# Will this change to a Trainium2 kernel pass its check?

The kernel runs 3 model parts in a row (ast, sdxl, stablelm) on the 8 cores of one Trainium2 chip. It is written with Tile and Bass and kept as a source tree under src/, which a build step joins into one file. The check builds it, runs it in the instruction-level simulator with the race detector on, and compares the outputs with a reference. The source before the change passes.

## The change

~~~diff
--- a/src/ast/attention.py
+++ b/src/ast/attention.py
@@ -3,10 +3,12 @@
 from src.common.mlp import Norm, share
 from src.common.qkv import GROUPS, Split, kqv
 from src.common.residual import project
-def qkv(k, p, i, x, pieces, filler):
+def qkv(k, p, i, x, pieces, filler, after_share=None):
     cols = p.cols
-    norm = Norm(CHUNKS, EPS, lambda c: cols.get(("g_a", i), c), lambda c: cols.get(("b_a", i), c), on_act=2, groups=GROUPS)
-    share(k, p, norm, x, pieces, filler, buffer=p.hTq)
+    g, b = (lambda c, key=key: p.early.get((key, i), c) for key in ("g_a", "b_a"))
+    share(k, p, Norm(CHUNKS, EPS, g, b, on_act=2, groups=GROUPS), x, pieces, filler, buffer=p.hTq)
+    if after_share:
+        after_share()
     k.warm(5, k.arena.banks[5])
     for tally, mark in p.h_ready:
         tally.wait(k.nc.tensor, mark)
@@ -17,7 +19,7 @@
     k.loaded(f"b_o{i}", nc.vector)
     m = k.dve.tick(nc.vector.tensor_tensor(p.xb[:, :WIDTH], p.x[:, :WIDTH], p.wide_of("b_o", i), op=ALU.add))
     tally, mark = p.got["mix"]
-    k.stream.window((60, 61)[i], (tally, mark))
+    k.stream.window((40, 38)[i], (tally, mark))
     tally.wait(nc.tensor, mark)
     return project(k, p, f"ast{i}_o", p.mix_in, CHUNKS, PIECES, k.arena.banks[0:2], m)
 
--- a/src/ast/layer.py
+++ b/src/ast/layer.py
@@ -5,27 +5,35 @@
 from src.common.consts import clear_qk, zero_row
 from src.common.dims import CORES, OWN
 from src.sdxl import memory
-def run(k, p, warm, constants, sdxl):
+def run(k, p, warm, more_loads, stages, sdxl):
     nc = k.nc
-    clear_qk(k, p.Q, p.K, p.V)
     loaded = k.loaded("x", nc.vector)
     pieces = [(0, 384, *loaded), (384, WIDTH, *loaded)]
-    k.warm(14, k.arena.banks[5])
-    p.cols.turn(k.arena.banks[0])
+    k.warm(8, k.arena.banks[5])
+    p.early.turn(k.arena.banks[0])
+    def first_steps():
+        p.cols.turn(k.arena.banks[6])
+        clear_qk(k, p.Q, p.K, p.V)
+        p.x_mark = k.dve.tick(nc.vector.tensor_copy(p.x[:, :WIDTH], p.x_in[:]))
     for i in range(LAYERS):
         x = p.x_in if i == 0 else p.x
         p.ones = zero_row(k, p.Q) if i else 0
-        qkv(k, p, i, x, pieces, warm)
         if i == 0:
-            p.x_mark = k.dve.tick(nc.vector.tensor_copy(p.x[:, :WIDTH], p.x_in[:]))
+            qkv(k, p, i, x, pieces, warm, first_steps)
+        else:
+            qkv(k, p, i, x, pieces, lambda: (memory.turn(k, sdxl), k.warm(5, k.arena.banks[5])))
         v_bias = lambda u, i=i: p.cols.by_layer("b_v", i, u // 2)
-        attend(k, p, HEADS, window=(31, 31)[i], before=constants if i == 1 else None, v_bias=v_bias)
+        attend(k, p, HEADS, window=(31, 31)[i], v_bias=v_bias)
         if i == 0:
-            p.more_loads()
+            more_loads()
         pieces = out(k, p, i)
         if i == 1:
             sdxl.load_wide(k, ("b_o",))
-        pieces = mlp(k, p, i, pieces, i == LAYERS - 1, warm, (lambda: memory.send(k, sdxl)) if i == 1 else None)
+        if i == 0:
+            pieces = mlp(k, p, i, pieces, False, warm)
+        else:
+            between = {4 * (n + 1): stage for n, stage in enumerate(stages)}
+            pieces = mlp(k, p, i, pieces, True, lambda: memory.keys_values(k, sdxl), lambda: memory.send(k, sdxl), between)
     return pieces
 def gather(k, p, y0_all):
     k.dve.wait(k.nc.gpsimd, p.x_mark)
--- a/src/ast/mlp.py
+++ b/src/ast/mlp.py
@@ -1,7 +1,7 @@
 from src.ast.config import CHUNKS, EPS, OWN_BLOCKS, PIECES
 from src.common.dims import ALU, OWN
 from src.common.mlp import Mlp, Norm, biased, hidden, share
-def mlp(k, p, i, pieces, last, filler, after_share=None):
+def mlp(k, p, i, pieces, last, filler, after_share=None, between={}):
     cols = p.cols
     norm = Norm(CHUNKS, EPS, lambda c: cols.get(("g_m", i), c), lambda c: cols.get(("b_m", i), c), on_act=2, groups=(((0,), None), ((1,), "pair")))
     c = Mlp(
@@ -19,7 +19,7 @@
     if after_share:
         after_share()
     xb_mark = biased(k, p, c)
-    hidden(k, p, c)
+    hidden(k, p, c, between)
     sibling(k, p, i)
     return own(k, p, i, xb_mark, p.y0 if last else p.x)
 def product(k, p, i, group, bank, at, cols, stop):
--- a/src/ast/plan.py
+++ b/src/ast/plan.py
@@ -5,15 +5,19 @@
 from src.common.dims import BF16, DIE, F32, HEAD, OWN, P, UNIT
 from src.common.stream import Entry, Side, rows
 from src.common.tally import Slot
-COLUMN_KEYS = ("g_a", "b_a", "g_m", "b_m", "b_up")
+EARLY_KEYS = ("g_a", "b_a")
+COLUMN_KEYS = ("g_m", "b_m", "b_up")
 WIDE_KEYS = ("b_o", "b_down")
 OWN_HEADS = HEADS.units * HEAD
+def early_columns(k):
+    parts = [(key, k.ins[f"ast_{key}"].rearrange("l n -> (l n)")) for key in EARLY_KEYS]
+    return Columns(k, "ast_early", KEPT + KEPT_PLAN["cols"][0], parts, SHARED + SHARED_PLAN["scratch"][0])
 def columns(k):
     parts = [(key, k.ins[f"ast_{key}"].rearrange("l n -> (l n)")) for key in COLUMN_KEYS]
     b_k, b_q, b_v = (k.ins[f"ast_b_{key}"] for key in "kqv")
     parts.append(("b_kq", [(0, 0, b_k[:, 0:P]), (2, 0, b_k[:, P:]), (2, HEAD, b_q[:, :HEAD]), (4, 0, b_q[:, HEAD:])]))
     parts.append(("b_v", [(0, 0, b_v[:, 0:P]), (2, 0, b_v[:, P:]), (2, HEAD, b_v[:, :HEAD])]))
-    return Columns(k, "ast", KEPT + KEPT_PLAN["cols"][0], parts, SHARED + SHARED_PLAN["scratch"][0])
+    return Columns(k, "ast", KEPT + KEPT_PLAN["cols"][0] + 96, parts, SHARED + SHARED_PLAN["scratch"][0] + 256)
 def weights(k):
     out = []
     for i in range(LAYERS):
@@ -47,7 +51,7 @@
         self.part = a.shared("ast_part", [OWN, WIDTH], BF16)
         self.sums_in = a.shared("ast_sums", [OWN, WIDTH], BF16)
         self.got = {}
-        self.cols = columns(k)
+        self.early, self.cols = early_columns(k), columns(k)
     def wide_of(self, key, layer, cols=WIDTH):
         return self.wide[:, WIDE_KEYS.index(key) * 2 + layer, :cols]
     def load_wide(self, k, i, keys=WIDE_KEYS):
--- a/src/common/consts.py
+++ b/src/common/consts.py
@@ -1,4 +1,4 @@
-from src.common.dims import ACTF, ALU, BF16, F32, P
+from src.common.dims import ACTF, ALU, BF16, F32, HEAD, P
 def identity(k):
     nc, ident = k.nc, k.ident
     m = k.pool.tick(nc.gpsimd.memset(ident[:], 1.0))
@@ -57,7 +57,7 @@
     nc = k.nc
     k.dve.tick(nc.vector.memset(Q[64:P], 0.0))
     k.dve.tick(nc.vector.memset(K[64:P], 0.0))
-    k.dve.tick(nc.vector.memset(V[:, 0], 1.0))
+    k.dve.tick(nc.vector.memset(V[:, 0, :, :, HEAD:], 1.0))
     k.dve.wait(nc.scalar, k.dve.at)
     k.act.tick(nc.scalar.activation(K[64:65], K[64:65], ACTF.Copy, scale=0.0, bias=1.0))
 def zero_row(k, Q):
--- a/src/common/mlp.py
+++ b/src/common/mlp.py
@@ -33,7 +33,7 @@
 def biased(k, p, c):
     k.loaded(c.wide[0], k.nc.vector)
     return k.dve.tick(k.nc.vector.tensor_tensor(p.xb[:, : c.width], p.x[:, : c.width], c.wide[1], op=ALU.add))
-def hidden(k, p, c):
+def hidden(k, p, c, between={}):
     nc, banks = k.nc, k.arena.banks
     unit = 0
     k.warm(5, banks[5])
@@ -49,6 +49,8 @@
         n = len(slots)
         cols = slice(slots[0] * OWN, (slots[-1] + 1) * OWN)
         for m in range(c.blocks):
+            if unit in between:
+                between[unit]()
             out = p.hid[:, m, cols]
             for i, name in enumerate(names):
                 bank = banks[(len(names) * unit + i) % 6]
--- a/src/schedule.py
+++ b/src/schedule.py
@@ -22,10 +22,11 @@
     a = ast_plan.Plan(k)
     s = sdxl_plan.Plan(k, a)
     q = lm_plan.Plan(k, s)
-    with section(k, "ast"):
+    with section(k, "ast_sdxl", apart=(y0_all,), late=lambda: hand_over(k, y0_all, "y0", ranks=(0,))):
         k.stream.add(stream_order(k, a, s, q))
+        k.stream.window(9)
+        a.early.load(nc.scalar)
         a.cols.load(nc.scalar)
-        k.stream.window(17)
         q.load_table(k)
         k.start_warm()
         identity(k)
@@ -33,23 +34,16 @@
         memory.constants(k, s)
         def warm():
             k.warm(10, k.arena.banks[5])
-        def constants():
-            memory.turn(k, s)
-            s.cols.turn(k.arena.banks[5])
-            lm_plan.constants(k, q, *k.arena.banks[4:6])
-            memory.keys_values(k, s)
         def more_loads():
             s.cols.load(nc.sync)
             q.cols.load(nc.sync)
             q.load_angles(k)
-        a.more_loads = more_loads
-        pieces = ast.run(k, a, warm, constants, s)
-    with section(k, "sdxl_attention", apart=(y0_all,), late=lambda: hand_over(k, y0_all, "y0", ranks=(0,))):
-        pieces = sdxl.attention(k, s, a.y0, pieces, a.x_mark, lambda: ast.gather(k, a, y0_all))
+        stages = [lambda: s.cols.turn(k.arena.banks[6]), *lm_plan.constants(k, q, *k.arena.banks[6:8])]
+        pieces = ast.run(k, a, warm, more_loads, stages, s)
+        sdxl.attention(k, s, a.y0, pieces, a.x_mark, lambda: ast.gather(k, a, y0_all))
     store(tc, outs[0], y0_all)
-    with section(k, "sdxl"):
-        pieces = sdxl.rest(k, s, pieces, lambda: lm.clear(k, q))
-    with section(k, "lm_norm", apart=(y1_all,), late=lambda: hand_over(k, y1_all, "y1", ranks=(0,), eng=nc.sync)):
+    with section(k, "sdxl_lm", apart=(y1_all,), late=lambda: hand_over(k, y1_all, "y1", ranks=(0,), eng=nc.sync)):
+        pieces = sdxl.rest(k, s, a.y0, lambda: lm.clear(k, q))
         lm.norm(k, q, pieces)
         sdxl.gather(k, s, y1_all)
     store(tc, outs[1], y1_all)
--- a/src/sdxl/layer.py
+++ b/src/sdxl/layer.py
@@ -12,11 +12,10 @@
     qkv(k, p, y0, pieces)
     gather()
     attend(k, p, HEADS, window=39, before=lambda: memory.spread_values(k, p), gelu=False)
+def rest(k, p, y0, after_share):
     p.load_wide(k, ("b_co", "b_down"))
     memory.clear_q2(k, p)
-    return out(k, p, y0)
-def rest(k, p, pieces, after_share):
-    return mlp(k, p, cross(k, p, pieces), after_share)
+    return mlp(k, p, cross(k, p, out(k, p, y0)), after_share)
 def gather(k, p, y1_all):
     k.dve.wait(k.nc.gpsimd, p.x_mark)
     k.exchange.send("y1", lambda me, to: [(p.y1[:, :], y1_all[me * OWN : (me + 1) * OWN, :])] if to == 0 else [])
--- a/src/sdxl/plan.py
+++ b/src/sdxl/plan.py
@@ -57,7 +57,7 @@
         return self.wide[:, WIDE_KEYS.index(key), :]
     def columns(self, k):
         parts = [(key, k.ins[f"sdxl_{key}"][:]) for key in COLUMN_KEYS]
-        return Columns(k, "sdxl", KEPT + KEPT_PLAN["cols"][0] + 480, parts, SHARED + SHARED_PLAN["scratch"][0] + 256)
+        return Columns(k, "sdxl", KEPT + KEPT_PLAN["cols"][0] + 480, parts, SHARED + SHARED_PLAN["scratch"][0] + 512)
     def memory_items(self, k):
         return [
             Side("mem", lambda: k.side("mem", self.mem[:], k.ins["sdxl_mem"][:, :]), 4096),
--- a/src/sdxl/self_attention.py
+++ b/src/sdxl/self_attention.py
@@ -29,7 +29,7 @@
     k.dve.tick(nc.vector.tensor_tensor(p.xb[:, :WRAP], y0[:, :], bias[:, :WRAP], op=ALU.add))
     m = k.dve.tick(nc.vector.tensor_tensor(p.xb[:, WRAP:], y0[:, : WIDTH - WRAP], bias[:, WRAP:], op=ALU.add))
     tally, mark = p.got["mix"]
-    k.stream.window(39, (tally, mark))
+    k.stream.window(52, (tally, mark))
     tally.wait(nc.tensor, mark)
     ex.sent("y0").wait(nc.vector, ex.sent("y0").at)
     return project(k, p, "sdxl_o", p.mix_in, CHUNKS, PIECES, k.arena.banks[0:4], m)
--- a/src/stablelm/plan.py
+++ b/src/stablelm/plan.py
@@ -44,12 +44,12 @@
         self.y = a.shared("lm_y", [P, 3, OWN_COLS], BF16)
         self.nmb, self.recs = a.kept("nmb", [P, 4, 4], BF16, tag="lm_nmb"), sdxl.maxima[2]
         self.rows = [k.nc.dram_tensor(f"y2_{t}", [n, WIDTH], BF16) for t, (_, n) in enumerate(BLOCKS)]
-        scratch = SHARED + SHARED_PLAN["scratch"][0] + 768
+        scratch = SHARED + SHARED_PLAN["scratch"][0] + 1024
         self.angles = a.put("lm_angles", [P, 2, 3, ROTARY], BF16, scratch)
         self.anglesT = a.put("lm_anglesT", [32, 2, POSITIONS], BF16, scratch + 192)
     def columns(self, k):
         parts = [(key, k.ins[f"stablelm_{key}"][:]) for key in COLUMN_KEYS]
-        return Columns(k, "lm", KEPT + KEPT_PLAN["cols"][0] + 832, parts, SHARED + SHARED_PLAN["scratch"][0] + 512)
+        return Columns(k, "lm", KEPT + KEPT_PLAN["cols"][0] + 832, parts, SHARED + SHARED_PLAN["scratch"][0] + 768)
     def load_angles(self, k):
         queue = k.nc.sync
         for i, key in enumerate(("cos", "sin")):
@@ -62,38 +62,37 @@
         k.loads["lm_table"].tick(k.nc.gpsimd.dma_start(out=self.tables[:], in_=table[:]), 16)
 def constants(k, p, bank_a, bank_b):
     nc, pool = k.nc, nc_pool(k)
-    p.cols.turn(bank_a)
-    first = p.cols.first["b_a"]
-    p.shift_mark = k.dve.tick(nc.vector.tensor_copy(p.shift[:], p.cols.cols[:, first : first + CHUNKS]))
-    k.loaded("lm_angles", nc.tensor)
-    k.loaded("lm_table", nc.tensor)
-    for i in range(2):
-        bank = bank_b
-        bank.claim(nc.tensor)
-        out = bank.ap.bitcast(BF16)
+    def columns():
+        p.cols.turn(bank_b)
+        first = p.cols.first["b_a"]
+        p.shift_mark = k.dve.tick(nc.vector.tensor_copy(p.shift[:], p.cols.cols[:, first : first + CHUNKS]))
+        k.dve.wait(nc.vector, k.dve.tick(nc.vector.memset(p.anglesT[:], 1.0)))
+        pool(lambda: nc.gpsimd.memset(p.masks[:], 0.0))
+        for i, sign in ((0, 1), (1, -1)):
+            pool(
+                lambda: nc.gpsimd.affine_select(
+                    out=p.masks[:, i], in_=p.masks[:, i], pattern=[[-sign, P]], compare_op=ALU.is_ge, fill=NEVER, base=0, channel_multiplier=sign
+                )
+            )
+    def turn(i):
+        k.loaded("lm_angles", nc.tensor)
+        bank_a.claim(nc.tensor)
+        out = bank_a.ap.bitcast(BF16)
         for c in range(3):
             n = min(P, POSITIONS - c * P)
             ins = nc.tensor.transpose(out[:ROTARY, c * P : c * P + n], p.angles[:n, i, c, :], k.ident[:n, :n])
         k.pe.wait(nc.vector, k.pe.tick(ins))
-        if i == 0:
-            m = k.dve.tick(nc.vector.memset(p.anglesT[:], 1.0))
-            k.dve.wait(nc.vector, m)
-        m = k.dve.tick(nc.vector.tensor_copy(p.anglesT[:ROTARY, i, :], out[:ROTARY, :POSITIONS]))
-        bank.give(k.dve)
-        k.dve.wait(nc.tensor, m)
-        bank = bank_a
-        bank.claim(nc.tensor)
-        ins = nc.tensor.matmul(bank.ap[:, :POSITIONS], lhsT=p.tables[:32, P:], rhs=p.anglesT[:, i, :], start=True, stop=True)
+        p.turned_mark = k.dve.tick(nc.vector.tensor_copy(p.anglesT[:ROTARY, i, :], out[:ROTARY, :POSITIONS]))
+        bank_a.give(k.dve)
+    def spread(i):
+        k.loaded("lm_table", nc.tensor)
+        k.dve.wait(nc.tensor, p.turned_mark)
+        bank_b.claim(nc.tensor)
+        ins = nc.tensor.matmul(bank_b.ap[:, :POSITIONS], lhsT=p.tables[:32, P:], rhs=p.anglesT[:, i, :], start=True, stop=True)
         k.pe.wait(nc.vector, k.pe.tick(ins))
-        k.dve.tick(nc.vector.tensor_copy((p.cos, p.sin)[i][:, :POSITIONS], bank.ap[:, :POSITIONS]))
-        bank.give(k.dve)
-    pool(lambda: nc.gpsimd.memset(p.masks[:], 0.0))
-    for i, sign in ((0, 1), (1, -1)):
-        pool(
-            lambda: nc.gpsimd.affine_select(
-                out=p.masks[:, i], in_=p.masks[:, i], pattern=[[-sign, P]], compare_op=ALU.is_ge, fill=NEVER, base=0, channel_multiplier=sign
-            )
-        )
+        k.dve.tick(nc.vector.tensor_copy((p.cos, p.sin)[i][:, :POSITIONS], bank_b.ap[:, :POSITIONS]))
+        bank_b.give(k.dve)
+    return [columns, lambda: turn(0), lambda: (spread(0), turn(1)), lambda: spread(1)]
 def nc_pool(k):
     def run(emit):
         k.pool.wait(k.nc.gpsimd, k.pool.at)
~~~

## Review

The diff puts the later ast columns at cols plus 96, uses scratch offsets of plus 256, 512, 768 and 1024 (the last for the lm angles), and turns the early columns in bank 0 and the other columns in banks 6 and 7. Where are KEPT_PLAN, SHARED_PLAN, the class Columns and the methods put, kept and shared defined?

~~~text
$ grep -rnE 'KEPT_PLAN|SHARED_PLAN|class Columns|class Bank|banks\[|def (put|kept|shared|claim|give|turn|section|clear_qk|window|keys_values|send|constants)\b|"scratch"|"cols"' src
src/sdxl/self_attention.py:19:    share(k, p, norm, y0, pieces, lambda: k.warm(10, k.arena.banks[5]), buffer=p.hTq, blocks=WRAP // 128)
src/sdxl/self_attention.py:20:    k.warm(5, k.arena.banks[5])
src/sdxl/self_attention.py:35:    return project(k, p, "sdxl_o", p.mix_in, CHUNKS, PIECES, k.arena.banks[0:4], m)
src/sdxl/mlp.py:30:    share(k, p, norm, p.x, pieces, lambda: k.warm(10, k.arena.banks[5]))
src/sdxl/mlp.py:43:            bank = banks[n % 6]
src/sdxl/mlp.py:72:    banks = k.arena.banks[0:4]
src/sdxl/plan.py:1:from src.common.arena import KEPT, KEPT_PLAN, SHARED, SHARED_PLAN
src/sdxl/plan.py:40:        self.v_own = a.put("v_own", [MEM, OWN_KV], BF16, KEPT + KEPT_PLAN["kvc"][0] + 512)
src/sdxl/plan.py:60:        return Columns(k, "sdxl", KEPT + KEPT_PLAN["cols"][0] + 480, parts, SHARED + SHARED_PLAN["scratch"][0] + 256)
src/sdxl/memory.py:3:def constants(k, p):
src/sdxl/memory.py:17:def turn(k, p):
src/sdxl/memory.py:21:        bank = banks[4 + h]
src/sdxl/memory.py:32:def keys_values(k, p):
src/sdxl/memory.py:36:    nc, bank = k.nc, k.arena.banks[4]
src/sdxl/memory.py:52:    nc, bank = k.nc, k.arena.banks[5]
src/sdxl/memory.py:63:def send(k, p):
src/sdxl/cross_attention.py:12:    filler = lambda: k.warm(10, k.arena.banks[5])
src/sdxl/cross_attention.py:13:    ready = layer_norm(k, p.x, sources, EPS, CHUNKS, g, b, k.arena.banks[6:8], on_act=3, filler=filler)
src/sdxl/cross_attention.py:14:    k.warm(3, k.arena.banks[5])
src/sdxl/cross_attention.py:17:    for half, bank in enumerate(k.arena.banks[0:2]):
src/sdxl/cross_attention.py:33:    bank = k.arena.banks[n % 2]
src/sdxl/cross_attention.py:44:    nc, bank = k.nc, k.arena.banks[7]
src/sdxl/cross_attention.py:62:        bank = k.arena.banks[2 + half]
src/sdxl/cross_attention.py:78:        bank = k.arena.banks[4 + half]
src/sdxl/cross_attention.py:93:def turn(k, p, g, mark):
src/sdxl/cross_attention.py:94:    nc, bank = k.nc, k.arena.banks[6]
src/sdxl/cross_attention.py:115:        k.warm(n, k.arena.banks[5])
src/sdxl/cross_attention.py:141:    return project(k, p, "sdxl_co", p.mix_in, CHUNKS, PIECES, k.arena.banks[0:4], xb_mark)
src/schedule.py:35:            k.warm(10, k.arena.banks[5])
src/schedule.py:36:        def constants():
src/schedule.py:38:            s.cols.turn(k.arena.banks[5])
src/schedule.py:39:            lm_plan.constants(k, q, *k.arena.banks[4:6])
src/common/norm.py:46:    groups = [(0, split, banks[0], nc.vector, k.dve), (split, blocks, banks[1], nc.scalar, k.act)]
src/common/section.py:6:def section(k, name, apart=(), also=(), late=lambda: None):
src/common/arena.py:5:KEPT_PLAN = dict(
src/common/arena.py:34:SHARED_PLAN = dict(
src/common/arena.py:96:    def put(self, name, shape, dtype, offset):
src/common/arena.py:100:    def kept(self, name, shape, dtype, tag=None):
src/common/arena.py:101:        off, size = KEPT_PLAN[name]
src/common/arena.py:103:    def shared(self, name, shape, dtype, tag=None):
(99 lines in all)
~~~

The grep showed KEPT_PLAN at line 5 and SHARED_PLAN at line 34 of src/common/arena.py, but cut the list before Columns. Which byte ranges do cols and scratch hold, and what lies beside or over scratch at plus 256 to plus 1024?

~~~text
$ cat -n src/common/arena.py | sed -n '1,80p'
1	from src.common.dims import BANK, BF16, F32, P
2	from src.common.tally import Slot
3	RING = 91 * 1024
4	KEPT = RING
5	KEPT_PLAN = dict(
6	    ident=(0, 256),
7	    cols=(256, 1024),
8	    wide=(1280, 9216),
9	    x=(10496, 5120),
10	    xb=(15616, 5120),
11	    xn=(20736, 2560),
12	    hT=(23296, 1920),
13	    mix_in=(25216, 1920),
14	    stats=(27136, 192),
15	    small=(27328, 64),
16	    nm2=(27392, 64),
17	    nmb=(27456, 64),
18	    recs=(27520, 64),
19	    onehot=(27584, 1024),
20	    nmc=(28608, 64),
21	    nmcT=(28672, 1152),
22	    kvc=(29824, 832),
23	    lm_tables=(30656, 512),
24	    lm_cos=(31168, 672),
25	    lm_sin=(31840, 672),
26	    lm_masks=(32512, 512),
27	    idle=(33024, 1024),
28	    lm_shift=(34048, 32),
29	    lm_bias=(34080, 32),
30	    token=(34112, 64),
31	)
32	KEPT_BYTES = 34176
33	SHARED = KEPT + KEPT_BYTES
34	SHARED_PLAN = dict(
35	    Q=(0, 3840),
36	    K=(3840, 7680),
37	    V=(11520, 3968),
38	    PT0=(15488, 4608),
39	    PT1=(20096, 4608),
40	    mixT=(24704, 2304),
41	    mixn0=(27008, 384),
42	    mixn1=(27392, 384),
43	    ast_hTq=(49920, 4608),
44	    sdxl_hTq=(57600, 7680),
45	    scratch=(30336, 2304),
46	    KTc=(33280, 2560),
47	    Vs=(27776, 2560),
48	    Vc=(35840, 3840),
49	    mem=(57600, 4096),
50	    memT=(61696, 4096),
51	    q2=(7680, 3840),
52	    PTc=(39680, 3840),
53	    mix_tok=(27904, 2560),
54	    hT_all=(49920, 7680),
55	    sdxl_part=(21760, 7680),
56	    ast_hT=(39680, 2304),
57	    ast_hid=(41984, 4608),
58	    ast_part=(46592, 1536),
59	    ast_sums=(48128, 1536),
60	    sums_in=(39680, 10240),
61	    hid=(57600, 7680),
62	    act0=(65280, 768),
63	    act1=(66048, 768),
64	    lm_hT=(0, 7680),
65	    lm_xres=(12288, 1536),
66	    lm_mix_all=(13824, 10240),
67	    lm_q=(24064, 1344),
68	    lm_k=(25408, 1344),
69	    lm_t0=(26752, 1344),
70	    lm_t1=(28096, 1344),
71	    lm_spun0=(29440, 1344),
72	    lm_spun1=(30784, 1344),
73	    lm_Q=(32128, 2688),
74	    lm_K=(34816, 2688),
75	    lm_PT0=(37504, 1920),
76	    lm_PT1=(39424, 1920),
77	    lm_V=(41344, 1600),
78	    lm_mix=(42944, 1536),
79	    lm_mixT=(44480, 1280),
80	    lm_vT=(45760, 1344),
~~~

The lines put scratch at SHARED plus 30336 to 32640, Vs up to 30336, KTc from 33280 and mix_tok at 27904 to 30464; cols has 1024 bytes from KEPT plus 256; bank claim and give are not in them. What do the rest of the plan, put and shared say about tile release?

~~~text
$ cat -n src/common/arena.py | sed -n '81,140p'
81	    lm_x_odd=(47104, 2560),
82	    lm_y=(49664, 1536),
83	)
84	SHARED_BYTES = 66816
85	TOTAL = SHARED + SHARED_BYTES
86	class Arena:
87	    def __init__(self, nc):
88	        self.nc = nc
89	        base = nc.alloc_sbuf_tensor("arena", [P, TOTAL // 4], F32)
90	        self.start = nc.sbuf_base - TOTAL if nc.sbuf_base >= TOTAL else 0
91	        self.base = base
92	        self.placed = []
93	        self.ring = self.put("ring", [P, RING // 2], BF16, 0)
94	        self.psum = nc.alloc_psum_tensor("psum", [P, 8, BANK], F32)
95	        self.banks = [Slot(self.psum[:, i, :]) for i in range(8)]
96	    def put(self, name, shape, dtype, offset):
97	        t = self.nc.alloc_sbuf_tensor_at(name, list(shape), dtype, offset=self.start + offset)
98	        self.placed.append(t)
99	        return t
100	    def kept(self, name, shape, dtype, tag=None):
101	        off, size = KEPT_PLAN[name]
102	        return self._fit(tag or name, shape, dtype, KEPT + off, size)
103	    def shared(self, name, shape, dtype, tag=None):
104	        off, size = SHARED_PLAN[name]
105	        return self._fit(tag or name, shape, dtype, SHARED + off, size)
106	    def _fit(self, name, shape, dtype, offset, size):
107	        need = (2 if dtype == BF16 else 4)
108	        for n in shape[1:]:
109	            need *= n
110	        assert need <= size, (name, shape, need, size)
111	        return self.put(name, shape, dtype, offset)
~~~

The lines up to 80 of src/common/arena.py showed the plan but not the order of calls. The diff's hunks in src/ast/layer.py and src/schedule.py move memory.turn and keys_values; send stays the after_share of the layer 1 mlp. Which banks, tiles and waits do they use, and which of these waits are on marks that another place must set first?

~~~text
$ cat -n src/sdxl/memory.py | sed -n '1,80p'
1	from src.common.dims import BF16, HEAD, P
2	from src.sdxl.config import MEM, MEM_CHUNKS, OWN_KV
3	def constants(k, p):
4	    nc = k.nc
5	    def pool(emit):
6	        k.pool.wait(nc.gpsimd, k.pool.at)
7	        k.pool.tick(emit())
8	    pool(lambda: nc.gpsimd.memset(p.Vc[:, :, HEAD], 1.0))
9	    pool(lambda: nc.gpsimd.memset(p.nmcT[:], 0.0))
10	    pool(lambda: nc.gpsimd.tensor_copy(p.onehot[:], k.ident[:, 0:4].unsqueeze(2).to_broadcast([P, 4, P])))
11	def clear_q2(k, p):
12	    nc = k.nc
13	    k.pe.wait(nc.gpsimd, k.pe.at)
14	    for side, rows in ((0, slice(HEAD, P)), (1, slice(0, HEAD))):
15	        k.pool.wait(nc.gpsimd, k.pool.at)
16	        k.pool.tick(nc.gpsimd.memset(p.q2[rows, :, side, :], 0.0))
17	def turn(k, p):
18	    nc, banks = k.nc, k.arena.banks
19	    k.loaded("mem", nc.tensor)
20	    for h in range(2):
21	        bank = banks[4 + h]
22	        bank.claim(nc.tensor)
23	        out = bank.ap.bitcast(BF16)
24	        for j in range(8):
25	            c = 8 * h + j
26	            ins = nc.tensor.transpose(out[:, j * P : (j + 1) * P], p.mem[:, c * P : (c + 1) * P], k.ident[:])
27	        k.pe.wait(nc.scalar, k.pe.tick(ins))
28	        dst = p.memT[:, 8 * h : 8 * h + 8, :]
29	        k.act.tick(nc.scalar.copy(dst, out.rearrange("p (c m) -> p c m", c=8)))
30	        bank.give(k.act)
31	    p.memT_mark = k.act.at
32	def keys_values(k, p):
33	    keys(k, p)
34	    values(k, p)
35	def keys(k, p):
36	    nc, bank = k.nc, k.arena.banks[4]
37	    w = k.stream.use("sdxl_ck")
38	    k.act.wait(nc.tensor, p.memT_mark)
39	    bank.claim(nc.tensor)
40	    for rows, col in ((P, 0), (OWN_KV - P, P)):
41	        for c in range(MEM_CHUNKS):
42	            ins = nc.tensor.matmul(
43	                bank.ap[:rows, col : col + MEM], lhsT=w[:, c, col : col + rows], rhs=p.memT[:, c, :], start=c == 0, stop=c == MEM_CHUNKS - 1
44	            )
45	    m = k.pe.tick(ins)
46	    k.stream.release("sdxl_ck", m)
47	    k.pe.wait(nc.scalar, m)
48	    k.act.tick(nc.scalar.copy(p.k_own[:, 0, :], bank.ap[:, :MEM]))
49	    k.act.tick(nc.scalar.copy(p.k_own[: OWN_KV - P, 1, :], bank.ap[: OWN_KV - P, MEM : 2 * MEM]))
50	    bank.give(k.act)
51	def values(k, p):
52	    nc, bank = k.nc, k.arena.banks[5]
53	    w = k.stream.use("sdxl_cv")
54	    bank.claim(nc.tensor)
55	    for c in range(MEM_CHUNKS):
56	        ins = nc.tensor.matmul(bank.ap[:, :OWN_KV], lhsT=p.memT[:, c, :], rhs=w[:, c, :], start=c == 0, stop=c == MEM_CHUNKS - 1)
57	    m = k.pe.tick(ins)
58	    k.stream.release("sdxl_cv", m)
59	    k.pe.wait(nc.scalar, m)
60	    k.act.tick(nc.scalar.copy(p.v_own[:], bank.ap[:, :OWN_KV]))
61	    bank.give(k.act)
62	    p.v_own_mark = k.act.at
63	def send(k, p):
64	    k.act.wait(k.nc.gpsimd, p.v_own_mark)
65	    k.exchange.send("memory", lambda me, to: key_moves(p, me) + value_moves(p, me))
66	    p.got["memory"] = k.exchange.got("memory", 8)
67	def cuts(start, count, *steps):
68	    edges = {0, count}
69	    for origin, step in steps:
70	        edges |= {e for e in range(1, count) if (start + e - origin) % step == 0}
71	    edges = sorted(edges)
72	    return [(a, b - a) for a, b in zip(edges, edges[1:])]
73	def key_moves(p, me):
74	    out, first = [], OWN_KV * me
75	    for s, n in cuts(first, OWN_KV, (0, P), (first, P)):
76	        g = first + s
77	        out.append((p.k_own[s % P : s % P + n, s // P, :], p.KTc[g % P : g % P + n, g // P, :]))
78	    return out
79	def value_moves(p, me):
80	    return [(p.v_own[:], p.Vs[:, OWN_KV * me : OWN_KV * (me + 1)])]
~~~

src/sdxl/memory.py shows turn and keys_values in banks 4 and 5, a wait on memT_mark in keys and one on v_own_mark in send; put keeps no release of old tiles. memT (61696, 4096) overlaps sdxl_hTq (57600, 7680) and ends 512 bytes beyond it. From the calls of share and hidden in the diff: where does share run the filler against its exchange, and which banks does hidden use when a stage runs between units?

~~~text
$ cat -n src/common/mlp.py | sed -n '1,80p'
1	from src.common.dims import ACTF, ALU, OWN, P
2	from src.common.norm import layer_norm
3	class Norm:
4	    def __init__(self, chunks, eps, gain, shift, on_act, groups, lands_on=(), **layer_norm):
5	        self.chunks, self.eps, self.gain, self.shift, self.on_act = chunks, eps, gain, shift, on_act
6	        self.groups, self.lands_on, self.layer_norm = groups, lands_on, layer_norm
7	class Mlp:
8	    def __init__(self, layer, chunks, blocks, gated, bias, wide, norm, entry, windows):
9	        self.layer, self.chunks, self.blocks, self.gated = layer, chunks, blocks, gated
10	        self.bias, self.wide, self.groups, self.norm, self.entry, self.windows = bias, wide, norm.groups, norm, entry, windows
11	        self.width = chunks * P
12	def share(k, p, c, x, pieces, filler=None, buffer=None, blocks=None):
13	    nc, ex = k.nc, k.exchange
14	    sources = [(x[:, a:z], tally, mark) for a, z, tally, mark in pieces]
15	    buffer = p.hT_all if buffer is None else buffer
16	    out, sent = buffer[:, 0], ex.sent(c.groups[-1][1])
17	    for eng in (nc.vector, nc.scalar):
18	        sent.wait(eng, sent.at)
19	        if p.h_pair_read:
20	            p.h_pair_read[0].wait(eng, p.h_pair_read[1])
21	    p.h_ready = layer_norm(k, x, sources, c.eps, blocks or c.chunks, c.gain, c.shift, k.arena.banks[6:8], c.on_act, out=out, filler=filler, **c.layer_norm)
22	    for tally, mark in p.h_ready:
23	        tally.wait(nc.gpsimd, mark)
24	    if c.lands_on:
25	        ex.drain(*c.lands_on)
26	    src = out.rearrange("p c n -> p (c n)")
27	    names = {s: name for slots, name in c.groups for s in slots if s}
28	    to_slot = lambda me, to: [(src, buffer[:, me ^ to].rearrange("p c n -> p (c n)"))]
29	    ex.send(c.groups[-1][1], to_slot, distances=list(names), ends=lambda d: names[d])
30	    for slots, name in c.groups:
31	        if name:
32	            p.got[name] = ex.got(name, len([s for s in slots if s]))
33	def biased(k, p, c):
34	    k.loaded(c.wide[0], k.nc.vector)
35	    return k.dve.tick(k.nc.vector.tensor_tensor(p.xb[:, : c.width], p.x[:, : c.width], c.wide[1], op=ALU.add))
36	def hidden(k, p, c):
37	    nc, banks = k.nc, k.arena.banks
38	    unit = 0
39	    k.warm(5, banks[5])
40	    names = ("gate", "up") if c.gated else ("up",)
41	    for tally, mark in p.h_ready:
42	        tally.wait(nc.tensor, mark)
43	    for slots, got in c.groups:
44	        if got:
45	            tally, mark = p.got[got]
46	            tally.wait(nc.tensor, mark)
47	        if c.windows.get(got):
48	            k.stream.window(c.windows[got], (tally, mark))
49	        n = len(slots)
50	        cols = slice(slots[0] * OWN, (slots[-1] + 1) * OWN)
51	        for m in range(c.blocks):
52	            out = p.hid[:, m, cols]
53	            for i, name in enumerate(names):
54	                bank = banks[(len(names) * unit + i) % 6]
55	                entry, block, last = c.entry(name, m)
56	                w = k.stream.use(entry)
57	                bank.claim(nc.tensor)
58	                for j in range(c.chunks):
59	                    ins = nc.tensor.matmul(
60	                        bank.ap[:, : n * OWN].rearrange("p (r n) -> p r n", r=n),
61	                        lhsT=w[:, j, block * P : (block + 1) * P],
62	                        rhs=p.hT_all[:, slots[0] : slots[-1] + 1, j, :],
63	                        start=j == 0,
64	                        stop=j == c.chunks - 1,
65	                    )
66	                mark = k.pe.tick(ins)
67	                if last and slots is c.groups[-1][0]:
68	                    k.stream.release(entry, mark)
69	                bias, src = c.bias(name, m), bank.ap[:, : n * OWN]
70	                if i == 0:
71	                    act = p.acts[unit % 2] if c.gated else None
72	                    k.pe.wait(nc.scalar, mark)
73	                    if c.gated:
74	                        act.claim(nc.scalar)
75	                    a = k.act.tick(nc.scalar.activation(act.ap[:, : n * OWN] if c.gated else out, src, ACTF.Gelu_apprx_tanh, bias=bias))
76	                    bank.give(k.act)
77	                else:
78	                    k.pe.wait(nc.vector, mark)
79	                    k.act.wait(nc.vector, a)
80	                    k.dve.tick(nc.vector.scalar_tensor_tensor(out, src, bias, act.ap[:, : n * OWN], ALU.add, ALU.mult))
~~~

share writes the local norm into buffer slot 0, then sends it to slot me xor to of peers, with ex.drain only when lands_on is set; hidden claims banks 0 to 5 only. src/sdxl/self_attention.py line 19 uses p.hTq over mem and memT: what Norm, groups and lands_on does it give, and what waits stand before the send?

~~~text
$ cat -n src/sdxl/self_attention.py | sed -n '1,40p'
1	from src.common.dims import ALU
2	from src.common.mlp import Norm, share
3	from src.common.qkv import GROUPS, Split, kqv
4	from src.common.residual import project
5	from src.sdxl.config import CHUNKS, EPS, HEADS, PIECES, WIDTH
6	WRAP = 768
7	def qkv(k, p, y0, pieces):
8	    cols = p.cols
9	    norm = Norm(
10	        CHUNKS,
11	        EPS,
12	        lambda c: cols.get("g_a", c),
13	        lambda c: cols.get("b_a", c),
14	        on_act=3,
15	        groups=GROUPS,
16	        targets=lambda b: [b, b + 6] if b < 4 else [b],
17	    )
18	    pieces = pieces + [(0, WIDTH - WRAP, *pieces[-1][2:])]
19	    share(k, p, norm, y0, pieces, lambda: k.warm(10, k.arena.banks[5]), buffer=p.hTq, blocks=WRAP // 128)
20	    k.warm(5, k.arena.banks[5])
21	    for tally, mark in p.h_ready:
22	        tally.wait(k.nc.tensor, mark)
23	    kqv(k, p, Split("sdxl", HEADS, CHUNKS))
24	def out(k, p, y0):
25	    nc, ex = k.nc, k.exchange
26	    bias = p.wide_of("b_o")
27	    k.loaded("sdxl_b_o", nc.vector)
28	    k.dve.wait(nc.vector, p.x_mark)
29	    k.dve.tick(nc.vector.tensor_tensor(p.xb[:, :WRAP], y0[:, :], bias[:, :WRAP], op=ALU.add))
30	    m = k.dve.tick(nc.vector.tensor_tensor(p.xb[:, WRAP:], y0[:, : WIDTH - WRAP], bias[:, WRAP:], op=ALU.add))
31	    tally, mark = p.got["mix"]
32	    k.stream.window(39, (tally, mark))
33	    tally.wait(nc.tensor, mark)
34	    ex.sent("y0").wait(nc.vector, ex.sent("y0").at)
35	    return project(k, p, "sdxl_o", p.mix_in, CHUNKS, PIECES, k.arena.banks[0:4], m)
~~~

The diff removes the section boundary between ast and sdxl_attention and makes the SDXL share follow in one section. Over which exchange names and distances do the ast sums, the pair and group sends and the drain run, so that a peer's write into sdxl_hTq could follow this core's read of memT?

~~~text
$ grep -rnE 'ex\.send|exchange\.send|ex\.got|exchange\.got|drain|ex\.sent|exchange\.sent|GROUPS|lands_on|h_pair_read|hTq|k\.got|all_core|barrier|def (_?send|got|sent|ends|begin|end|reset)\b' src
src/sdxl/self_attention.py:3:from src.common.qkv import GROUPS, Split, kqv
src/sdxl/self_attention.py:15:        groups=GROUPS,
src/sdxl/self_attention.py:19:    share(k, p, norm, y0, pieces, lambda: k.warm(10, k.arena.banks[5]), buffer=p.hTq, blocks=WRAP // 128)
src/sdxl/self_attention.py:34:    ex.sent("y0").wait(nc.vector, ex.sent("y0").at)
src/sdxl/layer.py:22:    k.exchange.send("y1", lambda me, to: [(p.y1[:, :], y1_all[me * OWN : (me + 1) * OWN, :])] if to == 0 else [])
src/sdxl/layer.py:23:    k.exchange.got("y1", CORES)
src/sdxl/mlp.py:15:        lands_on=("k", "v", "mix", "memory", "past"),
src/sdxl/mlp.py:65:    k.exchange.send("sums", lambda me, to: moves, distances=(slot,), ends=lambda d: f"sums{d}")
src/sdxl/mlp.py:68:    got = {slot: ex.got(f"sums{slot}", 1) for slot in (3, 2, 1)}
src/sdxl/plan.py:33:        self.hTq, self.h_pair_read = a.shared("sdxl_hTq", [P, DIE, CHUNKS, OWN], BF16), None
src/sdxl/memory.py:63:def send(k, p):
src/sdxl/memory.py:65:    k.exchange.send("memory", lambda me, to: key_moves(p, me) + value_moves(p, me))
src/sdxl/memory.py:66:    p.got["memory"] = k.exchange.got("memory", 8)
src/sdxl/cross_attention.py:6:GROUPS = ((0, 4), (4, 4), (8, 2))
src/sdxl/cross_attention.py:45:    first, count = GROUPS[g]
src/sdxl/cross_attention.py:58:    first, count = GROUPS[g]
src/sdxl/cross_attention.py:76:    first, count = GROUPS[g]
src/sdxl/cross_attention.py:95:    first, count = GROUPS[g]
src/sdxl/cross_attention.py:112:    k.exchange.sent("mix").wait(nc.vector, k.exchange.sent("mix").at)
src/schedule.py:60:        k.exchange.drain()
src/common/arena.py:43:    ast_hTq=(49920, 4608),
src/common/arena.py:44:    sdxl_hTq=(57600, 7680),
src/common/mlp.py:4:    def __init__(self, chunks, eps, gain, shift, on_act, groups, lands_on=(), **layer_norm):
src/common/mlp.py:6:        self.groups, self.lands_on, self.layer_norm = groups, lands_on, layer_norm
src/common/mlp.py:16:    out, sent = buffer[:, 0], ex.sent(c.groups[-1][1])
src/common/mlp.py:19:        if p.h_pair_read:
src/common/mlp.py:20:            p.h_pair_read[0].wait(eng, p.h_pair_read[1])
src/common/mlp.py:24:    if c.lands_on:
src/common/mlp.py:25:        ex.drain(*c.lands_on)
src/common/mlp.py:29:    ex.send(c.groups[-1][1], to_slot, distances=list(names), ends=lambda d: names[d])
src/common/mlp.py:32:            p.got[name] = ex.got(name, len([s for s in slots if s]))
src/common/mlp.py:84:    p.h_pair_read = (k.pe, k.pe.at)
src/common/exchange.py:15:    def sent(self, name):
src/common/exchange.py:19:    def send(self, name, plan, distances=range(CORES), ends=None):
src/common/exchange.py:71:    def got(self, name, senders):
src/common/exchange.py:73:    def drain(self, *names):
src/common/attend.py:8:        ex.drain("k", "v")
src/common/attend.py:10:        ex.send("mix", mix_plan(heads, u, p.mixT, p.mix_in), distances=range(DIE))
src/common/attend.py:12:            n = ex.sent("past").at // 8
src/common/attend.py:13:            ex.send("past", lambda me, to: [(k.ident[:32, 0:1], k.token[:, n : n + 1])], distances=(DIE,))
(71 lines in all)
~~~

sdxl/self_attention.py lines 9 to 19 give no lands_on, so share line 24 drains nothing, and sdxl/plan.py line 33 sets h_pair_read to None. Hazard 1 is a peer's share write into sdxl_hTq over memT in a late keys_values. Does send in src/common/exchange.py hold any handshake with the receiver, and how do got and drain count?

~~~text
$ cat -n src/common/exchange.py | sed -n '1,80p'
1	from concourse import bass
2	from src.common.chip import ARMS, ENGINES, FAR, NEAR, place_of, rank_of
3	from src.common.dims import CORES, DIE
4	from src.common.tally import Tally
5	PORTS = 32
6	class Exchange:
7	    def __init__(self, k):
8	        self.k, self.nc = k, k.nc
9	        self.arrivals, self.departures = {}, {}
10	        self.engines = {}
11	    def arrived(self, name):
12	        if name not in self.arrivals:
13	            self.arrivals[name] = Tally(self.k.tc, f"arrived_{name}")
14	        return self.arrivals[name]
15	    def sent(self, name):
16	        if name not in self.departures:
17	            self.departures[name] = Tally(self.k.tc, f"sent_{name}")
18	        return self.departures[name]
19	    def send(self, name, plan, distances=range(CORES), ends=None):
20	        ends = ends or (lambda d: name)
21	        near_only = all(d < DIE for d in distances)
22	        for d in distances:
23	            self.arrived(ends(d))
24	            self.engines[ends(d)] = 2 * ENGINES if near_only else ENGINES
25	        counts, idle = set(), []
26	        for arm in self.nc.gpsimd.switch_core_id(n=ARMS):
27	            me = rank_of(arm)
28	            transfers = []
29	            for mask, group in ((NEAR | FAR, range(0, 4)),) if near_only else ((NEAR, range(0, 4)), (FAR, range(4, 8))):
30	                pieces = []
31	                for d in distances:
32	                    if d not in group:
33	                        continue
34	                    moves = plan(me, me ^ d)
35	                    end = dict(write_sem=self.arrived(ends(d)).sem, **place_of(arm, me ^ d))
36	                    moves = [m for src, dst in moves for m in cut(src, dst)]
37	                    if mask == FAR:
38	                        moves = moves[len(moves) // 2 :] + moves[: len(moves) // 2]
39	                    pieces += [([src], [bass.Dst(dst, **end)]) for src, dst in moves]
40	                if pieces:
41	                    transfers.append(bass.RemoteDMATransfer(dma_engine_mask=mask, pieces=pieces))
42	            if transfers:
43	                self.nc.gpsimd.remote_dma_fused(transfers, local_sem=self.sent(name).sem)
44	                counts.add(ENGINES * (2 if near_only else len(transfers)))
45	            else:
46	                idle.append(rank_of(arm))
47	        assert len(counts) == 1, (name, counts)
48	        if idle:
49	            for arm in self.nc.gpsimd.switch_core_id(n=ARMS):
50	                if rank_of(arm) in idle:
51	                    self.nc.gpsimd.sem_inc(self.sent(name).sem, max(counts))
52	        self.sent(name).expect(counts.pop())
53	    def spread(self, name, src, slot, eng):
54	        self.send(name, lambda me, to: [(src, slot(me))], distances=(2, 4, 6, 1), ends=lambda d: f"{name}{d}")
55	        copy, tally = (eng.tensor_copy, self.k.dve) if eng is self.nc.vector else (eng.copy, self.k.act)
56	        for arm in eng.switch_core_id(n=ARMS):
57	            copy(slot(rank_of(arm)), src).then_inc(tally.sem, 1)
58	        marks = [(tally, tally.expect(1)), self.got(f"{name}1", 1)]
59	        for d in (2, 4, 6):
60	            tally, mark = self.got(f"{name}{d}", 1)
61	            marks.append((tally, mark))
62	            tally.wait(self.nc.gpsimd, mark)
63	            self.send(f"{name}_on", lambda me, to, d=d: [(slot(me ^ d), slot(me ^ d))], distances=(1,))
64	        return marks + [self.got(f"{name}_on", 3)]
65	    def reached(self, eng, marks, halfway):
66	        tally, mark = marks[2]
67	        tally.wait(eng, mark)
68	        halfway()
69	        for tally, mark in marks:
70	            tally.wait(eng, mark)
71	    def got(self, name, senders):
72	        return self.arrived(name), self.arrived(name).expect(self.engines[name] * senders)
73	    def drain(self, *names):
74	        for name, tally in self.departures.items():
75	            if not names or name in names:
76	                tally.wait(self.nc.gpsimd, tally.at)
77	def cut(src, dst):
78	    side = dst if "SB" in str(dst.space) else src
79	    first, n = side.start_partition(), side.shape[0]
80	    edges = [0] + [e for e in range(1, n) if (first + e) % PORTS == 0] + [n]
~~~

The grep named src/common/attend.py lines 8 to 13 as senders of mix and past, and its before hook formerly ran keys_values ahead of these. Where does before stand against the mix send, and to whom does past go?

~~~text
$ cat -n src/common/attend.py | sed -n '1,70p'
1	from src.common.dims import ACTF, ALU, AXIS, BF16, DIE, HEAD, P, SCALE, UNIT
2	from src.common.heads import by_chunk, mix_plan
3	def attend(k, p, heads, window, before=None, gelu=True, v_bias=None):
4	    ex, nc = k.exchange, k.nc
5	    att = Attention(k, heads, p)
6	    k.stream.window(window, p.got["v"])
7	    def after_unit(u):
8	        ex.drain("k", "v")
9	        k.act.wait(nc.gpsimd, k.act.at)
10	        ex.send("mix", mix_plan(heads, u, p.mixT, p.mix_in), distances=range(DIE))
11	        if u == heads.units - 1:
12	            n = ex.sent("past").at // 8
13	            ex.send("past", lambda me, to: [(k.ident[:32, 0:1], k.token[:, n : n + 1])], distances=(DIE,))
14	            p.got["past"] = ex.got("past", 1)
15	    ready = [(k.pool, p.ones), (k.act, k.act.at), (k.dve, k.dve.at)]
16	    ex.sent("mix").wait(nc.scalar, ex.sent("mix").at)
17	    if before:
18	        before()
19	    k.warm(2, k.arena.banks[7])
20	    att.run(ready, p.got["k"], p.got["v"], after_unit, v_bias)
21	    p.got["mix"] = ex.got("mix", DIE * heads.units)
22	    if gelu:
23	        nc.scalar.preload_act_table(ACTF.Gelu_apprx_tanh)
24	    k.warm(8, k.arena.banks[5])
25	class Attention:
26	    def __init__(self, k, heads, p):
27	        self.k, self.h = k, heads
28	        self.Q, self.K, self.V, self.mixT, self.PT, self.mixn = p.Q, p.K, p.V, p.mixT, p.PT, p.mixn
29	        b = k.arena.banks
30	        self.s_banks, self.t_banks, self.a_bank, self.r_bank = b[0:2], [b[2:4], b[4:6]], b[6], b[7]
31	        self.nm2, self.nmb, self.recs = p.maxima
32	        self.row_marks, self.t_marks, self.norm_marks, self.scored = {}, {}, {}, 0
33	    def run(self, ready, far_k, far_v, after_unit, v_bias):
34	        nc = self.k.nc
35	        self.far_k, self.far_v, self.after_unit, self.v_bias = far_k, far_v, after_unit, v_bias
36	        for tally, mark in ready:
37	            tally.wait(nc.tensor, mark)
38	        last = self.h.units - 1
39	        steps = [(0, tb, half) for half in range(2) for tb in range(3)]
40	        steps += [(u, tb, half) for u in range(1, last + 1) for tb in range(3) for half in range(2)]
41	        def scores(n, warm=0):
42	            for s in steps[:n]:
43	                self.score(*s)
44	                self.k.warm(warm, self.a_bank, P)
45	            del steps[:n]
46	        scores(6, warm=1)
47	        self.row(0)
48	        scores(2)
49	        lag = None
50	        for u in range(last + 1):
51	            for j in range(3):
52	                self.probs(u, j)
53	                scores(1 if (u, j) > (0, 0) else 2)
54	                if lag is not None:
55	                    self.values(*lag)
56	                lag = (u, j)
57	                if j == 1 and u < last:
58	                    self.row(u + 1)
59	                if j == 2 and u > 0:
60	                    self.turn(u - 1)
61	                scores(1)
62	        self.values(*lag)
63	        self.turn(last)
64	    def score(self, u, tb, half):
65	        k, nc = self.k, self.k.nc
66	        q0, bank = u * UNIT, self.s_banks[self.scored % 2]
67	        self.scored += 1
68	        if half == 1:
69	            self.far_k[0].wait(nc.tensor, self.far_k[1])
70	        bank.claim(nc.tensor)
~~~

The diff calls sibling and own in src/ast/mlp.py after hidden, and the groups there name the pair only. From which distances do the sums come before y0 is written, and does that path make a sender of the SDXL share wait for the memT reads of peers at distances 2 and 3?

~~~text
$ cat -n src/ast/mlp.py | sed -n '1,75p'
1	from src.ast.config import CHUNKS, EPS, OWN_BLOCKS, PIECES
2	from src.common.dims import ALU, OWN
3	from src.common.mlp import Mlp, Norm, biased, hidden, share
4	def mlp(k, p, i, pieces, last, filler, after_share=None):
5	    cols = p.cols
6	    norm = Norm(CHUNKS, EPS, lambda c: cols.get(("g_m", i), c), lambda c: cols.get(("b_m", i), c), on_act=2, groups=(((0,), None), ((1,), "pair")))
7	    c = Mlp(
8	        f"ast{i}",
9	        CHUNKS,
10	        OWN_BLOCKS,
11	        gated=False,
12	        bias=lambda name, m: cols.get(("b_up", i), m),
13	        wide=(f"b_down{i}", p.wide_of("b_down", i)),
14	        norm=norm,
15	        entry=lambda name, m: (f"ast{i}_up{m // CHUNKS}", m % CHUNKS, m % CHUNKS == CHUNKS - 1),
16	        windows={},
17	    )
18	    share(k, p, norm, p.x, pieces, filler)
19	    if after_share:
20	        after_share()
21	    xb_mark = biased(k, p, c)
22	    hidden(k, p, c)
23	    sibling(k, p, i)
24	    return own(k, p, i, xb_mark, p.y0 if last else p.x)
25	def product(k, p, i, group, bank, at, cols, stop):
26	    for m in range(OWN_BLOCKS):
27	        w = k.stream.use(f"ast{i}_down{m // CHUNKS}")
28	        lhsT = p.hid[:, m, group * OWN : (group + 1) * OWN]
29	        ins = k.nc.tensor.matmul(bank.ap[:OWN, :cols], lhsT=lhsT, rhs=w[:, m % CHUNKS, at : at + cols], start=m == 0, stop=stop and m == OWN_BLOCKS - 1)
30	    return ins
31	def sibling(k, p, i):
32	    nc, ex = k.nc, k.exchange
33	    ex.sent("sum").wait(nc.vector, ex.sent("sum").at)
34	    for (_, _, at, cols), bank in zip(PIECES, k.arena.banks[0:2]):
35	        bank.claim(nc.tensor)
36	        k.pe.wait(nc.vector, k.pe.tick(product(k, p, i, 1, bank, at, cols, True)))
37	        k.dve.tick(nc.vector.tensor_copy(p.part[:, at : at + cols], bank.ap[:OWN, :cols]))
38	        bank.give(k.dve)
39	    k.dve.wait(nc.gpsimd, k.dve.at)
40	    ex.send("sum", lambda me, to: [(p.part[:], p.sums_in[:])], distances=(1,))
41	    p.got["sum"] = ex.got("sum", 1)
42	def own(k, p, i, xb_mark, x):
43	    nc, out = k.nc, []
44	    banks = k.arena.banks[2:4]
45	    for (_, _, at, cols), bank in zip(PIECES, banks):
46	        bank.claim(nc.tensor)
47	        ins = product(k, p, i, 0, bank, at, cols, False)
48	    m = k.pe.tick(ins)
49	    for j in range(2):
50	        k.stream.release(f"ast{i}_down{j}", m)
51	    tally, mark = p.got["sum"]
52	    tally.wait(nc.tensor, mark)
53	    for (_, _, at, cols), bank in zip(PIECES, banks):
54	        part = slice(at, at + cols)
55	        ins = nc.tensor.matmul(bank.ap[:OWN, :cols], lhsT=k.ident[:OWN, :OWN], rhs=p.sums_in[:, part], start=False, stop=True)
56	        k.pe.wait(nc.vector, k.pe.tick(ins))
57	        k.dve.wait(nc.vector, xb_mark)
58	        m = k.dve.tick(nc.vector.tensor_tensor(x[:, part], bank.ap[:OWN, :cols], p.xb[:, part], op=ALU.add))
59	        bank.give(k.dve)
60	        out.append((at, at + cols, k.dve, m))
61	    p.x_mark = k.dve.at
62	    return out
~~~

sibling sends sums to distance 1 only, and attend's before hook stood ahead of the mix sends to distances in range(DIE); send has no handshake with its receiver. Slots 2 and 3 of sdxl_hTq overlap memT. Where does layer_norm call filler, and does any wait on an arrival, such as memory or past, stand between the AST mlp and the SDXL share?

~~~text
$ grep -rnE 'filler\(|if filler|\.got\[|memory\.(keys|send|turn|spread)|reached\(|DIE =|CORES =|OWN =|GROUPS = |"past"|^def attention' src
src/main.py:3:DIE = ("core_b", "hbm")
src/sdxl/self_attention.py:31:    tally, mark = p.got["mix"]
src/sdxl/layer.py:9:def attention(k, p, y0, pieces, x_mark, gather):
src/sdxl/layer.py:14:    attend(k, p, HEADS, window=39, before=lambda: memory.spread_values(k, p), gelu=False)
src/sdxl/mlp.py:15:        lands_on=("k", "v", "mix", "memory", "past"),
src/sdxl/mlp.py:28:    tally, mark = p.got["past"]
src/sdxl/memory.py:66:    p.got["memory"] = k.exchange.got("memory", 8)
src/sdxl/memory.py:82:    tally, mark = p.got["memory"]
src/sdxl/cross_attention.py:6:GROUPS = ((0, 4), (4, 4), (8, 2))
src/schedule.py:37:            memory.turn(k, s)
src/schedule.py:40:            memory.keys_values(k, s)
src/common/norm.py:43:    if filler:
src/common/norm.py:44:        filler()
src/common/dims.py:3:CORES = 8
src/common/dims.py:4:DIE = 4
src/common/dims.py:6:OWN = TOKENS // CORES
src/common/mlp.py:32:            p.got[name] = ex.got(name, len([s for s in slots if s]))
src/common/mlp.py:45:            tally, mark = p.got[got]
src/common/exchange.py:65:    def reached(self, eng, marks, halfway):
src/common/attend.py:6:    k.stream.window(window, p.got["v"])
src/common/attend.py:12:            n = ex.sent("past").at // 8
src/common/attend.py:13:            ex.send("past", lambda me, to: [(k.ident[:32, 0:1], k.token[:, n : n + 1])], distances=(DIE,))
src/common/attend.py:14:            p.got["past"] = ex.got("past", 1)
src/common/attend.py:20:    att.run(ready, p.got["k"], p.got["v"], after_unit, v_bias)
src/common/attend.py:21:    p.got["mix"] = ex.got("mix", DIE * heads.units)
src/common/qkv.py:3:GROUPS = (((0,), None), ((1,), "pair_a"), ((2, 3), "die_a"))
src/common/qkv.py:14:            tally, mark = p.got[got]
src/common/qkv.py:21:            if "past" in p.got:
src/common/qkv.py:22:                tally, mark = p.got["past"]
src/common/qkv.py:40:    p.got[name] = k.exchange.got(name, 1)
src/ast/layer.py:28:        pieces = mlp(k, p, i, pieces, i == LAYERS - 1, warm, (lambda: memory.send(k, sdxl)) if i == 1 else None)
src/ast/mlp.py:41:    p.got["sum"] = ex.got("sum", 1)
src/ast/mlp.py:51:    tally, mark = p.got["sum"]
src/ast/attention.py:19:    tally, mark = p.got["mix"]
src/stablelm/config.py:5:OWN = 48
src/stablelm/output.py:7:    p.got["lm_mix", b] = k.exchange.spread(f"lm_mix{b}_", p.mixT[:, b, :], lambda r: p.mix_all[:, r, b, :], nc.scalar)
src/stablelm/output.py:11:    for tally, mark in p.got["lm_mix", 0]:
src/stablelm/output.py:13:    tally, mark = p.got["lm_x"]
src/stablelm/output.py:21:                ex.reached(nc.tensor, p.got["lm_mix", 1], lambda: k.warm(6, k.arena.banks[5]))
src/stablelm/inputs.py:18:    p.got["lm_h"] = ex.spread("lm_h", src, lambda r: p.hT_all[:, r].rearrange("p c n -> p (c n)"), nc.vector)
(44 lines in all)
~~~

src/common/norm.py lines 43 and 44 call filler once, and the memory and past waits shown (memory.py line 82, qkv.py line 22) follow the share call. No wait on an arrival from distances 2 and 3 is seen between the AST mlp and that call. The diff also alters windows and moves use and release of sdxl_ck: in src/common/stream.py, can a later release or a smaller window block or refuse loads?

~~~text
$ cat -n src/common/stream.py | sed -n '1,80p'
1	from src.common.arena import RING
2	from src.common.dims import P
3	from src.common.tally import Tally
4	STEP = 3200
5	AHEAD = 4
6	class Entry:
7	    def __init__(self, name, chunks, *sources):
8	        self.name, self.chunks, self.sources, cols = name, chunks, [], 0
9	        for src in sources:
10	            self.sources.append((cols, src.shape[-1], src))
11	            cols += src.shape[-1]
12	        self.cols = cols
13	        self.bytes = 2 * chunks * cols
14	        self.offset = self.ap = None
15	        self.marks = []
16	        self.freed = None
17	class Side:
18	    def __init__(self, name, emit, size):
19	        self.name, self.emit, self.bytes = name, emit, size
20	class Stream:
21	    def __init__(self, k):
22	        self.k, self.nc, self.eng = k, k.nc, k.nc.sync
23	        self.sems = [Tally(k.tc, f"load{i}") for i in range(2 * AHEAD)]
24	        self.queue, self.resident, self.by_name, self.late = [], [], {}, []
25	        self.head = 0
26	        self.steps = []
27	        self.ahead = 3
28	    def add(self, items):
29	        self.queue += items
30	        for e in items:
31	            assert e.name not in self.by_name, e.name
32	            self.by_name[e.name] = e
33	    def use(self, name, eng=None):
34	        e = self.by_name[name]
35	        while e.ap is None:
36	            self.late.append(self.queue[0].name)
37	            assert self._next(), f"{name}: the ring is too small for this order"
38	        for tally, mark in e.marks:
39	            tally.wait(eng or self.nc.tensor, mark)
40	        return e.ap
41	    def release(self, name, mark=None):
42	        self.by_name[name].freed = self.k.pe.at if mark is None else mark
43	    def window(self, kilobytes, *after):
44	        left = 1024 * kilobytes
45	        while self.queue and self.queue[0].bytes <= left:
46	            size = self.queue[0].bytes
47	            for tally, mark in after:
48	                tally.wait(self.eng, mark)
49	            if not self._next():
50	                return
51	            left -= size
52	    def _next(self):
53	        e = self.queue[0]
54	        if isinstance(e, Side):
55	            self.queue.pop(0)
56	            e.emit()
57	            return True
58	        at = self.head if self.head + e.bytes <= RING else 0
59	        over = [r for r in self.resident if r.offset < at + e.bytes and r.offset + r.bytes > at]
60	        if any(r.freed is None for r in over):
61	            return False
62	        self.queue.pop(0)
63	        for r in over:
64	            self.k.pe.wait(self.eng, r.freed)
65	        self.resident = [r for r in self.resident if r not in over] + [e]
66	        e.offset = at
67	        flat = self.k.arena.ring[:, at // 2 : at // 2 + e.bytes // 2]
68	        e.ap = flat.rearrange("p (c m) -> p c m", c=e.chunks)
69	        step = max(1, STEP // (2 * e.cols))
70	        for c in range(0, e.chunks, step):
71	            part = slice(c, min(c + step, e.chunks))
72	            self._step([(e.ap[:, part, at : at + n], src[:, part]) for at, n, src in e.sources])
73	        e.marks = self.steps[-AHEAD:]
74	        self.head = at + e.bytes
75	        return True
76	    def _step(self, moves):
77	        if len(self.steps) >= self.ahead:
78	            tally, mark = self.steps[-self.ahead]
79	            tally.wait(self.eng, mark)
80	        tally = self.sems[len(self.steps) % len(self.sems)]
~~~

stream.py lines 33 to 61 load late entries on use and refuse when a resident entry that must be overwritten has no release; whether the new windows reach that refusal was not worked out and stays open. The peer write over memT has no ordering line among those read. Does the check of the changed kernel report that race?

## Verdict

1. The change moves memory.keys_values from attend's before hook in AST layer 1 into the filler of that layer's mlp share (norm.py 43-44), and merges the sections ast and sdxl_attention.
2. keys and values read memT on the tensor engine (memory.py 43, 56). memT starts at 61696. sdxl_hTq starts at 57600 with 7680 bytes for DIE=4 slots, 1920 each: slot 2 is 61440-63360, slot 3 is 63360-65280. Both overlap memT.
3. Before, those reads preceded att.run and the mix sends to distances 0-3 (attend.py 10-20), so the mix arrivals at each peer ordered them; a section boundary also lay between.
4. Now they follow the mix wait (src/ast/attention.py 21). After it, the sums that make y0 come from distance 1 alone (ast/mlp.py 40-52). The SDXL share passes no lands_on (self_attention.py 9-19), h_pair_read is None (sdxl/plan.py 33), and send has no receiver handshake (exchange.py 19-52). The memory and past waits come later (memory.py 82, qkv.py 22). A peer at distance 2 or 3 can write slot 2 or 3 while memT is read. This weighs most: it likely fires as a data race.
5. Scratch: anglesT starts at 30336+1216=31552, 1728 bytes before KTc at 33280; likely closed. Open: the narrowed V memset, column counts in cols, bank 6 and 7 claims in layer_norm, stream windows (stream.py 60), section internals.

Forecast: data race.

## The check

~~~text
tile_stack_ast_sdxl_stablelm.py: 38 modules, 2154 lines
E   concourse.bass_interp.WorkerRaceCondition: Worker process crashed during simulation: 1 (exit code 1), 2 (exit code 1), 5 (exit code 1), 6 (exit code 1)
E   Worker 1 raised bass_rust.RaceCondition: Multi-core race on timed_kernel/sdxl_hTq_134: prior op issued by core 0, current op issued by core 2 (detected on core 0)
E   WRITE(timed_kernel/sdxl_hTq_134) without proper synchronization with prior op READ(timed_kernel/memT_137) which is core 0 PE instruction #739, but this WRITE is only synchronized with core 0 PE instructions through #686.
E   Prior Instruction I-5900 :  PE Matmult wait:S[load7]>=48 out=[dt.float32@psum_set+2560:[[4096, 128], [1, 160]]] in=[dt.bfloat16@timed_kernel/ring_94_set+32512:[[46592, 128], [1, 160]], dt.bfloat16@timed_kernel/memT_137_set:[[2048, 128], [1, 128]]] start_tensor_calc=True stop_tensor_calc=False tile_size=(128, 128) tile_position=(0, 0)  layer=timed_kernel
E   Current Instruction I-7120 :  PL RemoteDMAHostgenTriggerAnt out=[dt.bfloat16@timed_kernel/sdxl_hTq_134_set+960:[[3840, 32], [1, 960]], dt.bfloat16@timed_kernel/sdxl_hTq_134_set+123840:[[3840, 32], [1, 960]], dt.bfloat16@timed_kernel/sdxl_hTq_134_set+246720:[[3840, 32], [1, 960]], dt.bfloat16@timed_kernel/sdxl_hTq_134_set+369600:[[3840, 32], [1, 960]], dt.bfloat16@timed_kernel/sdxl_hTq_134_set+1920:[[3840, 32], [1, 960]], dt.bfloat16@timed_kernel/sdxl_hTq_134_set+124800:[[3840, 32], [1, 960]], dt.bfloat16@timed_kernel/sdxl_hTq_134_set+247680:[[3840, 32], [1, 960]], dt.bfloat16@timed_kernel/sdxl_hTq_134_set+370560:[[3840, 32], [1, 960]], dt.bfloat16@timed_kernel/sdxl_hTq_134_set+2880:[[3840, 32], [1, 960]], dt.bfloat16@timed_kernel/sdxl_hTq_134_set+125760:[[3840, 32], [1, 960]], dt.bfloat16@timed_kernel/sdxl_hTq_134_set+248640:[[3840, 32], [1, 960]], dt.bfloat16@timed_kernel/sdxl_hTq_134_set+371520:[[3840, 32], [1, 960]]] in=[dt.bfloat16@timed_kernel/sdxl_hTq_134_set:[[3840, 32], [1, 960]], dt.bfloat16@timed_kernel/sdxl_hTq_134_set+122880:[[3840, 32], [1, 960]], dt.bfloat16@timed_k
E   Prior READ AP: PhysicalAccessPattern(ap=[[2048, 128], [1, 128]], offset=0, dtype=dt.bfloat16, dynamic_ap_info=None, memref='timed_kernel/memT_137', memsetref='timed_kernel/memT_137_set', shape_register=None, bass_ap=None)
E   Current WRITE AP: PhysicalAccessPattern(ap=[[3840, 32], [1, 960]], offset=370560, dtype=dt.bfloat16, dynamic_ap_info=None, memref='timed_kernel/sdxl_hTq_134', memsetref='timed_kernel/sdxl_hTq_134_set', shape_register=None, bass_ap=None)
E   Shadow view of prior READ:795
E   Shadow view of current WRITE:1088
E   Prior Instruction Traceback:
E     File "test_sim_stack_ast_sdxl_stablelm.py", line 1161, in test_tile_stack_ast_sdxl_stablelm
E       _rtest()
E     File "test_sim_stack_ast_sdxl_stablelm.py", line 867, in test_tile_stack_ast_sdxl_stablelm
E       _ret = tile_stack_ast_sdxl_stablelm_kernel(tc, ins, outs)
E     File "src/main.py:35, in tile_stack_ast_sdxl_stablelm_kernel
E       schedule__run(tc, ins, outs)
E     File "src/schedule.py:42, in schedule__run
E       pieces = ast_layer__run(k, a, warm, more_loads, stages, s)
E     File "src/ast/layer.py:36, in ast_layer__run
E       pieces = ast_mlp__mlp(k, p, i, pieces, True, lambda: sdxl_memory__keys_values(k, sdxl), lambda: sdxl_memory__send(k, sdxl), between)
E     File "src/ast/mlp.py:18, in ast_mlp__mlp
E       common_mlp__share(k, p, norm, p.x, pieces, filler)
E     File "src/common/mlp.py:21, in common_mlp__share
E       p.h_ready = common_norm__layer_norm(k, x, sources, c.eps, blocks or c.chunks, c.gain, c.shift, k.arena.banks[6:8], c.on_act, out=out, filler=filler, **c.layer_norm)
E     File "src/common/norm.py:44, in common_norm__layer_norm
E       filler()
E     File "src/ast/layer.py:36, in <lambda>
E       pieces = ast_mlp__mlp(k, p, i, pieces, True, lambda: sdxl_memory__keys_values(k, sdxl), lambda: sdxl_memory__send(k, sdxl), between)
E     File "src/sdxl/memory.py:34, in sdxl_memory__keys_values
E       sdxl_memory__values(k, p)
E     File "src/sdxl/memory.py:56, in sdxl_memory__values
E       ins = nc.tensor.matmul(bank.ap[:, :sdxl_config__OWN_KV], lhsT=p.memT[:, c, :], rhs=w[:, c, :], start=c == 0, stop=c == sdxl_config__MEM_CHUNKS - 1)
E   Current Instruction Traceback:
E     File "test_sim_stack_ast_sdxl_stablelm.py", line 1161, in test_tile_stack_ast_sdxl_stablelm
E       _rtest()
E     File "test_sim_stack_ast_sdxl_stablelm.py", line 867, in test_tile_stack_ast_sdxl_stablelm
E       _ret = tile_stack_ast_sdxl_stablelm_kernel(tc, ins, outs)
E     File "src/main.py:35, in tile_stack_ast_sdxl_stablelm_kernel
E       schedule__run(tc, ins, outs)
E     File "src/schedule.py:43, in schedule__run
...
E       self.nc.gpsimd.remote_dma_fused(transfers, local_sem=self.sent(name).sem)
E     File "concourse/bass.py", line 778, in checked
E   (The other workers' errors are in this exception's `raised`, and on stderr.)
1 failed
~~~

## Finding the cause

The check confirmed the race: the write into sdxl_hTq by core 2 meets the read of memT in memory.values at src/sdxl/memory.py line 56 on core 0. Do the errors of the other workers in check.log name the same two tiles, or is there a second conflict to cure?

~~~text
$ grep -rnE 'raised |RaceCondition|without proper synchronization|Error|Prior Instruction I-|Exception' check.log
32:bass_rust.RaceCondition: Multi-core race on timed_kernel/sdxl_hTq_134: prior op issued by core 0, current op issued by core 2 (detected on core 0)
106:bass_rust.RaceCondition: Multi-core race on timed_kernel/sdxl_hTq_134: prior op issued by core 4, current op issued by core 6 (detected on core 4)
180:bass_rust.RaceCondition: Multi-core race on timed_kernel/sdxl_hTq_134: prior op issued by core 5, current op issued by core 6 (detected on core 5)
254:bass_rust.RaceCondition: Multi-core race on timed_kernel/sdxl_hTq_134: prior op issued by core 1, current op issued by core 2 (detected on core 1)
326:E   concourse.bass_interp.WorkerRaceCondition: Worker process crashed during simulation: 1 (exit code 1), 2 (exit code 1), 5 (exit code 1), 6 (exit code 1)
327:E   Worker 1 raised bass_rust.RaceCondition: Multi-core race on timed_kernel/sdxl_hTq_134: prior op issued by core 0, current op issued by core 2 (detected on core 0)
328:E   WRITE(timed_kernel/sdxl_hTq_134) without proper synchronization with prior op READ(timed_kernel/memT_137) which is core 0 PE instruction #739, but this WRITE is only synchronized with core 0 PE instructions through #686.
330:E   Prior Instruction I-5900 :  PE Matmult wait:S[load7]>=48 out=[dt.float32@psum_set+2560:[[4096, 128], [1, 160]]] in=[dt.bfloat16@timed_kernel/ring_94_set+32512:[[46592, 128], [1, 160]], dt.bfloat16@timed_kernel/memT_137_set:[[2048, 128], [1, 128]]] start_tensor_calc=True stop_tensor_calc=False tile_size=(128, 12
~~~

The prior output holds a race between sdxl_hTq and memT, and memory.send at src/sdxl/memory.py line 64 waits for v_own_mark before the memory exchange. Who else sends or waits under the name memory, and is its arrival mark kept, so that the sender's gpsimd could wait on it?

~~~text
$ grep -rnE '"memory"|memT|v_own_mark|sdxl_hTq|p\.hTq|p\.mem\b' src
src/sdxl/self_attention.py:19:    share(k, p, norm, y0, pieces, lambda: k.warm(10, k.arena.banks[5]), buffer=p.hTq, blocks=WRAP // 128)
src/sdxl/mlp.py:15:        lands_on=("k", "v", "mix", "memory", "past"),
src/sdxl/plan.py:33:        self.hTq, self.h_pair_read = a.shared("sdxl_hTq", [P, DIE, CHUNKS, OWN], BF16), None
src/sdxl/plan.py:38:        self.memT = a.shared("memT", [P, MEM_CHUNKS, MEM], BF16)
src/sdxl/memory.py:26:            ins = nc.tensor.transpose(out[:, j * P : (j + 1) * P], p.mem[:, c * P : (c + 1) * P], k.ident[:])
src/sdxl/memory.py:28:        dst = p.memT[:, 8 * h : 8 * h + 8, :]
src/sdxl/memory.py:31:    p.memT_mark = k.act.at
src/sdxl/memory.py:38:    k.act.wait(nc.tensor, p.memT_mark)
src/sdxl/memory.py:43:                bank.ap[:rows, col : col + MEM], lhsT=w[:, c, col : col + rows], rhs=p.memT[:, c, :], start=c == 0, stop=c == MEM_CHUNKS - 1
src/sdxl/memory.py:56:        ins = nc.tensor.matmul(bank.ap[:, :OWN_KV], lhsT=p.memT[:, c, :], rhs=w[:, c, :], start=c == 0, stop=c == MEM_CHUNKS - 1)
src/sdxl/memory.py:62:    p.v_own_mark = k.act.at
src/sdxl/memory.py:64:    k.act.wait(k.nc.gpsimd, p.v_own_mark)
src/sdxl/memory.py:65:    k.exchange.send("memory", lambda me, to: key_moves(p, me) + value_moves(p, me))
src/sdxl/memory.py:66:    p.got["memory"] = k.exchange.got("memory", 8)
src/sdxl/memory.py:82:    tally, mark = p.got["memory"]
src/common/arena.py:44:    sdxl_hTq=(57600, 7680),
src/common/arena.py:50:    memT=(61696, 4096),
src/common/qkv.py:48:        h = p.hTq[:, a:z, c, :].rearrange("p s (c t) -> p s c t", t=QUARTER)
src/common/qkv.py:73:        ins = nc.tensor.matmul(bank.ap[:OWN, :cols], lhsT=p.hTq[:, slot, c, :], rhs=w[:, c, :], start=c == 0, stop=c == s.chunks - 1)
src/ast/attention.py:9:    share(k, p, Norm(CHUNKS, EPS, g, b, on_act=2, groups=GROUPS), x, pieces, filler, buffer=p.hTq)
~~~

The wait and expect methods of Tally have so far been seen in use only. Does src/common/tally.py let one mark be waited for by two engines?

~~~text
$ cat -n src/common/tally.py | sed -n '1,60p'
1	class Tally:
2	    def __init__(self, tc, name):
3	        self.sem = tc.alloc_semaphore(name)
4	        self.at = 0
5	        self.seen = {}
6	    def tick(self, ins, by=1):
7	        ins.then_inc(self.sem, by)
8	        self.at += by
9	        return self.at
10	    def expect(self, by):
11	        self.at += by
12	        return self.at
13	    def wait(self, eng, mark):
14	        if mark > self.seen.get(eng.engine, 0):
15	            eng.wait_ge(self.sem, mark)
16	            self.seen[eng.engine] = mark
17	class Slot:
18	    def __init__(self, ap):
19	        self.ap = ap
20	        self.credits = []
21	    def claim(self, eng):
22	        for tally, mark in self.credits:
23	            tally.wait(eng, mark)
24	        self.credits = []
25	    def give(self, tally, mark=None):
26	        self.credits.append((tally, tally.at if mark is None else mark))
~~~

The section boundary was left open before the run. What did src/common/section.py do at a boundary?

~~~text
$ cat -n src/common/section.py | sed -n '1,60p'
1	from contextlib import contextmanager
2	from src.common.dims import CORES
3	from src.common.chip import ARMS, rank_of
4	from src.common.tally import Tally
5	@contextmanager
6	def section(k, name, apart=(), also=(), late=lambda: None):
7	    fin = Tally(k.tc, f"done_{name}")
8	    done = {(fin.sem, 1): [t[:] for t in [*k.arena.placed, *also] if t not in apart] + [k.arena.psum[:]]}
9	    k.section_done = done
10	    with k.tc.tile_critical(name=name, done=done):
11	        pool = k.nc.gpsimd
12	        for t in [*k.arena.placed, *also, *(t for t in apart if t not in k.arena.placed)]:
13	            pool.clobber_nop([pool.lower_ap(t[:])])
14	        yield
15	        for tally in (k.pe, k.act, k.dve, k.pool):
16	            tally.wait(pool, tally.at)
17	        pool.sem_inc(fin.sem, 1)
18	        late()
19	def hand_over(k, tensor, name, ranks=range(CORES), eng=None):
20	    eng, arrived = eng or k.nc.gpsimd, k.exchange.arrived(name)
21	    fin = Tally(k.tc, f"handed_{name}")
22	    for arm in eng.switch_core_id(n=ARMS):
23	        if rank_of(arm) in ranks:
24	            eng.wait_ge(arrived.sem, arrived.at)
25	    eng.sem_inc(fin.sem, 1)
26	    k.section_done[fin.sem, 1] = [tensor[:]]
~~~

The claims of banks 6 and 7 in layer_norm were left open. Do the lines of src/common/norm.py claim and give these banks?

~~~text
$ cat -n src/common/norm.py | sed -n '1,80p'
1	from src.common.dims import ACTF, ALU, BF16, F32, OWN, P
2	class NormBuffers:
3	    def __init__(self, k):
4	        a = k.arena
5	        self.stats = a.kept("stats", [OWN, 8, 6], F32)
6	        self.small = a.kept("small", [OWN, 8], F32)
7	        self.xn = a.kept("xn", [OWN, 1280], BF16)
8	        self.hT = a.kept("hT", [P, 10, OWN], BF16)
9	        self.xn_free = []
10	        self.hT_free = []
11	    def start(self, k):
12	        k.pool.tick(k.nc.gpsimd.memset(self.small[:, 7:8], -0.5))
13	def statistics(k, pieces, eps, again=0):
14	    nc, b = k.nc, k.norm
15	    V = nc.vector
16	    for i, (src, tally, mark) in enumerate(pieces):
17	        tally.wait(V, mark)
18	        k.dve.tick(V.bn_stats(b.stats[:, i, :], src))
19	    k.dve.wait(V, k.dve.at)
20	    n = len(pieces)
21	    if again:
22	        k.dve.wait(V, k.dve.tick(V.tensor_copy(b.stats[:, n : n + again, :], b.stats[:, :again, :])))
23	    mean, var, rs = b.small[:, 0:1], b.small[:, 1:2], b.small[:, 2:3]
24	    m = k.dve.tick(V.bn_aggr(b.small[:, 0:2], b.stats[:, : n + again, :].rearrange("p a b -> p (a b)")))
25	    k.dve.wait(V, m)
26	    k.dve.wait(nc.gpsimd, k.dve.tick(V.tensor_scalar(rs, var, eps, None, ALU.add)))
27	    k.pool.wait(nc.gpsimd, k.pool.at)
28	    k.pool.wait(V, k.pool.tick(nc.gpsimd.tensor_tensor(rs, rs, b.small[:, 7:8], op=ALU.pow)))
29	    return mean, rs
30	def layer_norm(k, x, pieces, eps, blocks, gain, shift, banks, on_act, targets=None, out=None, cols=None, again=0, filler=None):
31	    nc, b = k.nc, k.norm
32	    out = b.hT if out is None else out
33	    cols = cols or slice(0, OWN)
34	    targets = targets or (lambda block: [block])
35	    mean, rs = statistics(k, pieces, eps, again)
36	    for tally, mark in b.xn_free:
37	        tally.wait(nc.vector, mark)
38	    half = (blocks + 1) // 2
39	    marks = []
40	    for a, z in ((0, half), (half, blocks)):
41	        part = slice(a * P, z * P)
42	        marks.append(k.dve.tick(nc.vector.tensor_scalar(b.xn[:, part], x[:, part], mean, rs, ALU.subtract, ALU.mult)))
43	    if filler:
44	        filler()
45	    split = blocks - on_act
46	    groups = [(0, split, banks[0], nc.vector, k.dve), (split, blocks, banks[1], nc.scalar, k.act)]
47	    turned = []
48	    for a, z, bank, _, _ in groups:
49	        bank.claim(nc.tensor)
50	        for c in range(a, z):
51	            k.dve.wait(nc.tensor, marks[0 if c < half else 1])
52	            dst = bank.ap.bitcast(BF16)[:, (c - a) * OWN : (c - a + 1) * OWN]
53	            t = nc.tensor.transpose(dst, b.xn[:, c * P : (c + 1) * P], k.ident[:OWN, :OWN])
54	        turned.append(k.pe.tick(t))
55	    b.xn_free = [(k.pe, k.pe.at)]
56	    for (a, z, bank, eng, tally), mark in zip(groups, turned):
57	        k.pe.wait(eng, mark)
58	        for t2, m2 in b.hT_free:
59	            t2.wait(eng, m2)
60	        if gain is None:
61	            src = bank.ap.bitcast(BF16)[:, : (z - a) * OWN].rearrange("p (c n) -> p c n", n=OWN)[:, :, cols]
62	            dst = out[:, a:z, :]
63	            tally.tick(nc.vector.tensor_copy(dst, src) if eng is nc.vector else nc.scalar.copy(dst, src))
64	            bank.give(tally)
65	            continue
66	        for c in range(a, z):
67	            src = bank.ap.bitcast(BF16)[:, (c - a) * OWN : (c - a + 1) * OWN][:, cols]
68	            for to in targets(c):
69	                if eng is nc.vector:
70	                    k.dve.tick(nc.vector.tensor_scalar(out[:, to, :], src, gain(to), shift(to), ALU.mult, ALU.add))
71	                else:
72	                    k.act.tick(nc.scalar.activation(out[:, to, :], src, ACTF.Identity, bias=shift(to), scale=gain(to)))
73	        bank.give(tally)
74	    return [(k.dve, k.dve.at), (k.act, k.act.at)]
~~~

norm.py lines 49 and 73 claim and give banks 6 and 7; tally.py lines 13 to 16 keep seen marks per engine; section.py lines 15 to 17 wait for local tallies at a section's end. The four printed races name sdxl_hTq, and the one printed with its prior read names memT. Does a gpsimd wait for memory arrivals ahead of the SDXL share cure them?

The message names a remote write into sdxl_hTq by core 2 against the read of memT on core 0 in values (src/sdxl/memory.py line 56). Slots 2 and 3 of sdxl_hTq lie over memT. The change moved keys_values from attend's before hook, ahead of the layer 1 mix sends, to the filler of the layer 1 mlp share in src/ast/layer.py. After the mix the sender waits for sums from distance 1 alone, so a peer at distance 2 or 3 may still read memT when the SDXL share sends. Each core sends memory after v_own_mark (memory.py lines 64 and 65), which follows its last memT read, and the mark for eight senders is in p.got. A wait for that mark on gpsimd ahead of share restores the order.

~~~diff
--- a/src/sdxl/self_attention.py
+++ b/src/sdxl/self_attention.py
@@ -16,6 +16,8 @@
         targets=lambda b: [b, b + 6] if b < 4 else [b],
     )
     pieces = pieces + [(0, WIDTH - WRAP, *pieces[-1][2:])]
+    tally, mark = p.got["memory"]
+    tally.wait(k.nc.gpsimd, mark)
     share(k, p, norm, y0, pieces, lambda: k.warm(10, k.arena.banks[5]), buffer=p.hTq, blocks=WRAP // 128)
     k.warm(5, k.arena.banks[5])
     for tally, mark in p.h_ready:
~~~

The race between sdxl_hTq and memT should be gone, since the gpsimd wait carries each peer's last memT read to the sender. The check likely passes; the narrowed V memset and the stream windows have not been worked out and could still bring another error.

~~~text
tile_stack_ast_sdxl_stablelm.py: 38 modules, 2156 lines
Relative error of output 0 in the simulator: 3.940e-03
Relative error of output 1 in the simulator: 4.774e-03
Relative error of output 2 in the simulator: 4.948e-03
1 passed
~~~

## Why

The change moved memory.keys_values from attend's before hook, ahead of the layer 1 mix sends, into the filler of the layer 1 mlp share (src/ast/layer.py). Slots 2 and 3 of sdxl_hTq overlap memT (src/common/arena.py). After mix, y0 needs pair and sum arrivals from distance 1 alone, so a peer's SDXL share could write there during the memT reads. In the RaceCondition, core 2's write was synchronized with core 0 PE instructions through #686; the read (src/sdxl/memory.py line 56) was #739. With a gpsimd wait for the memory arrivals added before that share, the check passed. The merging of sections was not tested apart. The write raced when not ordered after an arrival sent following the receiver's last memT read, and held when it was: through mix before the change, memory after the fix.

Read before the verdict: src/common/arena.py:1-80, src/common/arena.py:81-140, src/sdxl/memory.py:1-80, src/common/mlp.py:1-80, src/sdxl/self_attention.py:1-40, src/common/exchange.py:1-80, src/common/attend.py:1-70, src/ast/mlp.py:1-75, src/common/stream.py:1-80.
